# Will this change to a Trainium2 kernel pass its check?

The kernel runs 3 model parts in a row (vith, minicpm2, bitnet) on the 8 cores of one Trainium2 chip. It is written with Tile and Bass and kept as a source tree under src/, which a build step joins into one file. The check builds it, runs it in the instruction-level simulator with the race detector on, and compares the outputs with a reference. The source before the change passes.

## The change

~~~diff
--- a/src/common/norm.py
+++ b/src/common/norm.py
@@ -28,7 +28,7 @@
     nc, tiles, n = k.nc, x.shape[1], x.shape[2]
     sq, xg = (flat(k.sb[f"nm_{kind}_{tag}"], tiles, n) for kind in ("sq", "xg"))
     mean = k.bank(BANK, 128, n)
-    wait(nc.tensor, k.act, x16_at)
+    wait(nc.tensor, k.dve, x16_at)
     v = column_sums(k, mean, x16, range(tiles))
     wait(nc.vector, k.dve, x_at)
     wait(nc.vector, k.pe, v)
--- a/src/common/partial.py
+++ b/src/common/partial.py
@@ -1,6 +1,6 @@
 from src.common.matmul import pipeline
 from src.common.section import wait
-def project(k, part, out, tiles, lhs, rhs, steps, banks, reads):
+def project(k, part, out, tiles, lhs, rhs, steps, banks, reads, every=None):
     nc, w = k.nc, part.width
     view = out.rearrange("p r (t n) -> p r t n", n=w)
     each = min(4, 512 // part.count)
@@ -11,6 +11,6 @@
         wait(engine, k.pe, v)
         dst = view[:, :, cuts[g][0] : cuts[g][-1] + 1, :]
         return line, line.mark(copy(dst, ps.rearrange("p (t r n) -> p r t n", t=len(cuts[g]), n=w)))
-    yield from pipeline(k, groups, banks, take)
+    yield from pipeline(k, groups, banks, take, every)
     k.finish(pe=[*banks, *reads], dve=[*banks, *k.named(out)], act=[*banks, *k.named(out)])
 
--- a/src/common/residual.py
+++ b/src/common/residual.py
@@ -9,14 +9,11 @@
         mm = nc.tensor.matmul(ps, lhsT=k.sb["ident"][:], rhs=rs[:, r, :], start=r == 0, stop=r == CORES - 1)
     v = k.pe.mark(mm)
     wait(nc.vector, k.pe, v)
-    out = x if keep else copy16
-    v = k.dve.mark(nc.vector.scalar_tensor_tensor(out, ps.rearrange("p (t n) -> p t n", n=n), scale, x, op0=ALU.mult, op1=ALU.add))
-    k.finish(pe=[bank, "ident", *k.named(rs)], dve=[bank, *k.named(x, out)])
-    copied = 0
-    if keep and copy16 is not None:
-        wait(nc.scalar, k.dve, v)
-        copied = k.act.mark(nc.scalar.copy(copy16, x))
-        k.finish(act=k.named(x, copy16))
+    x_at = copy_at = 0
+    for out in ([copy16] if copy16 is not None else []) + ([x] if keep else []):
+        v = k.dve.mark(nc.vector.scalar_tensor_tensor(out, ps.rearrange("p (t n) -> p t n", n=n), scale, x, op0=ALU.mult, op1=ALU.add))
+        x_at, copy_at = (v, copy_at) if out is x else (x_at, v)
+    k.finish(pe=[bank, "ident", *k.named(rs)], dve=[bank, *k.named(x, *([copy16] if copy16 is not None else []))])
     yield
-    return v, copied
+    return x_at, copy_at
 
--- a/src/main.py
+++ b/src/main.py
@@ -14,7 +14,7 @@
     nc = tc.nc
     arena = Arena(nc, consts.ENTRIES + vectors.ENTRIES + norm.ENTRIES + vith.ENTRIES + minicpm2.ENTRIES + bitnet.ENTRIES, STAGES)
     k = Kernel(tc, ins, outs, arena)
-    k.dram = {"v_out": nc.dram_tensor("v_out", [512, 1280], BF16), "m_out": nc.dram_tensor("m_out", [512, 1536], BF16)}
+    k.dram = {"v_out": nc.dram_tensor("v_out", [512, 1280], BF16, addr_space="Shared"), "m_out": nc.dram_tensor("m_out", [512, 1536], BF16, addr_space="Shared")}
     receivers = [name for name in arena.sb if name.startswith(RECEIVERS)]
     with tc.manual_schedule(), exchange.opened(k, [*receivers, *k.dram.values()]):
         run(k, Stream(k, vith.LOADS + bitnet.KEYS + minicpm2.LOADS + bitnet.LOADS, STAGES))
--- a/src/minicpm2/mlp.py
+++ b/src/minicpm2/mlp.py
@@ -38,11 +38,11 @@
     k.dve.mark(k.nc.vector.memset(k.sb["m_wo2"][64:128, :], 0.0))
     k.finish(dve=["m_wdown", "m_wo2"])
     yield
-def down(k, part, lo=0, hi=TILES):
+def down(k, part, every=None):
     sb, n = k.sb, part.name
     yield from partial.project(
-        k, part, sb[f"m_part{n}"][:], range(lo, hi),
+        k, part, sb[f"m_part{n}"][:], range(TILES),
         lambda s, m: sb["m_wdown"][:, s, m * 128 : (m + 1) * 128], lambda s: sb[f"m_hid{n}"][:, s, :],
-        HID_TILES, BANKS, ["m_wdown", f"m_hid{n}"],
+        HID_TILES, BANKS, ["m_wdown", f"m_hid{n}"], every,
     )
 
--- a/src/schedule.py
+++ b/src/schedule.py
@@ -45,7 +45,7 @@
     weave(k, "v_down0", v_mlp.down(k, V0), (stream.beside(3), 0, 1))
     v_oproj.share(k, V0)
     weave(k, "v_up1", v_mlp.up(k, V1), (stream.beside(4), 0, 1))
-    weave(k, "v_down1", v_mlp.down(k, V1), (_v0_to_m(k), 0, 1), (stream.beside(2), 0, 1))
+    weave(k, "v_down1", v_mlp.down(k, V1, every=5), (_v0_to_m(k), 0, 1), (stream.beside(2), 0, 1))
     m_norms.share(k, A)
     m_norms.share(k, B)
     v_oproj.share(k, V1)
@@ -66,18 +66,19 @@
     m_norms.share(k, C)
     weave(k, "m_norm2a", m_norms.second(k, A), (m_norms.keep_input(k, C), 2, 1))
     m_norms.share(k, A)
-    weave(k, "m_qkvc", m_qkv.run(k, C), (stream.beside(6), 0, 1))
+    weave(k, "m_qkvc", m_qkv.run(k, C), (v_output.turn(k, V0, (6, 7)), 0, 1), (stream.beside(6), 0, 1))
+    v_output.store(k, V0)
     weave(k, "m_gatea", m_mlp.gate_up(k, A, every=12, lag=1), (m_attention.run(k, C, (0,)), 0, 1))
     weave(k, "m_downa", m_mlp.down(k, A), (m_attention.run(k, C, (1,)), 0, 1))
     m_oproj.share(k, A)
-    weave(k, "m_attnc2", m_attention.run(k, C, (2,)), (v_output.turn(k, V0, (0, 1)), 0, 1))
+    weave(k, "m_attnc2", m_attention.run(k, C, (2,)), (v_output.turn(k, V1, (0, 1)), 0, 1))
+    v_output.store(k, V1)
     k.stage = "m_c"
+    weave(k, "b_first", _a_to_bitnet(k))
+    b_norms.share(k)
     weave(k, "m_oprojc", m_oproj.run(k, C))
     m_oproj.share(k, C)
-    v_output.store(k, V0)
-    weave(k, "b_first", _a_to_bitnet(k))
-    b_norms.share(k)
-    weave(k, "m_attnb0", m_attention.run(k, B, (0, 1)), (v_output.turn(k, V1, (0, 1)), 1, 1), (m_output.turn(k, A, (0, 1)), 4, 1))
+    weave(k, "m_attnb0", m_attention.run(k, B, (0, 1)), (m_output.turn(k, A, (0, 1)), 3, 1))
 def _a_to_bitnet(k):
     yield from m_output.finish(k, A)
     yield from b_norms.first(k, k.dve.count)
@@ -87,7 +88,6 @@
     b_qkv.share(k)
     weave(k, "m_norm2c", m_norms.second(k, C), (b_norms.keep_input(k), 1, 1))
     m_norms.share(k, C)
-    v_output.store(k, V1)
     b_norms.slices(k)
     m_output.store(k, A)
     weave(k, "m_attnb2", m_attention.run(k, B, (2,)), (stream.beside(5), 0, 1))
--- a/src/vith/mlp.py
+++ b/src/vith/mlp.py
@@ -19,11 +19,11 @@
     yield from pipeline(k, groups, banks, take, lag=lag)
     nc.scalar.preload_act_table_set(LN_EXP)
     k.finish(pe=[*banks, "v_wup", f"v_hall{n}"], act=[*banks, "vec", f"v_hid{n}"])
-def down(k, part, lo=0, hi=TILES):
+def down(k, part, every=None):
     sb, n = k.sb, part.name
     yield from partial.project(
-        k, part, sb[f"v_part{n}"][:], range(lo, hi),
+        k, part, sb[f"v_part{n}"][:], range(TILES),
         lambda s, m: sb["v_wdown"][:, s, m * 128 : (m + 1) * 128], lambda s: sb[f"v_hid{n}"][:, s, :],
-        HID_TILES, BANKS, ["v_wdown", f"v_hid{n}"],
+        HID_TILES, BANKS, ["v_wdown", f"v_hid{n}"], every,
     )
 
~~~

## Review

The change reorders several weaves in src/schedule.py, moves a wait in src/common/norm.py from the activation counter to the vector counter, and alters src/common/residual.py. This read asks what order of stages and weaves the unchanged schedule has.

~~~text
$ cat -n src/schedule.py | sed -n '1,80p'
1	from src.bitnet import cache as b_cache, down as b_down, mix as b_mix, mlp as b_mlp, norms as b_norms, oproj as b_oproj, qkv as b_qkv, rope as b_rope, scores as b_scores, tables as b_tables
2	from src.common import consts, vectors
3	from src.common.matmul import warm
4	from src.common.parts import A, B, C, V0, V1
5	from src.common.section import weave
6	from src.minicpm2 import attention as m_attention, mlp as m_mlp, norms as m_norms, oproj as m_oproj, output as m_output, qkv as m_qkv, tables as m_tables
7	from src.vith import attention as v_attention, embed, mlp as v_mlp, norms as v_norms, oproj as v_oproj, output as v_output, qkv as v_qkv
8	STAGES = ["start", "v_qkv", "v_attn", "v_mlp", "m_ab", "m_c", "b_attn", "b_oproj", "b_mlp", "tail", "end"]
9	def _start(k, stream):
10	    embed.load(k)
11	    embed.load_vectors(k)
12	    weave(k, "vectors_clear", vectors.clear(k))
13	    consts.build(k)
14	    stream.now(3)
15	    vectors.load(k)
16	    weave(k, "embed", embed.turn(k))
17	    for half in (V0, V1):
18	        weave(k, f"v_first{half.name}", v_norms.first(k, half))
19	        v_norms.share(k, half)
20	    m_tables.load(k, k.nc.sync)
21	    b_tables.load(k, k.nc.sync)
22	    m_tables.build(k)
23	    weave(k, "vectors", vectors.turn(k, 3))
24	    for half in (V0, V1):
25	        weave(k, f"v_bias{half.name}", v_norms.add_bias(k, half, "vith_b_o"))
26	    weave(k, "warm_start", warm(k, 3, 1, 8))
27	def _vith(k, stream):
28	    k.stage = "v_qkv"
29	    weave(k, "v_qkv0", v_qkv.run(k, V0), (stream.beside(6), 0, 1))
30	    weave(k, "v_qkv1", v_qkv.run(k, V1), (stream.beside(6), 0, 1))
31	    weave(k, "m_tables", m_tables.turn(k))
32	    weave(k, "b_tables", b_tables.build(k))
33	    k.stage = "v_attn"
34	    weave(k, "v_attn0", v_attention.run(k, V0), (stream.beside(6), 0, 1), (warm(k, 0, 6, 3), 0, 1))
35	    weave(k, "v_oproj0", v_oproj.run(k, V0))
36	    v_oproj.share(k, V0)
37	    weave(k, "v_attn1", v_attention.run(k, V1), (stream.beside(2), 0, 1), (warm(k, 0, 6, 3), 0, 1))
38	    weave(k, "v_norm0", v_norms.second(k, V0), (v_oproj.run(k, V1), 0, 1))
39	    v_norms.share(k, V0)
40	    v_oproj.share(k, V1)
41	    weave(k, "b_keys", b_cache.turns(k, [(lo, min(60, lo + 8), 3 + i % 5, i % 2 == 0) for i, lo in enumerate(range(0, 60, 8))]), (m_mlp.clear(k), 4, 1))
42	    k.stage = "v_mlp"
43	    weave(k, "v_up0", v_norms.second(k, V1), (v_mlp.up(k, V0, banks=(0, 1, 3, 4), lag=3), 0, 1), (stream.beside(6), 0, 1))
44	    v_norms.share(k, V1)
45	    weave(k, "v_down0", v_mlp.down(k, V0), (stream.beside(3), 0, 1))
46	    v_oproj.share(k, V0)
47	    weave(k, "v_up1", v_mlp.up(k, V1), (stream.beside(4), 0, 1))
48	    weave(k, "v_down1", v_mlp.down(k, V1), (_v0_to_m(k), 0, 1), (stream.beside(2), 0, 1))
49	    m_norms.share(k, A)
50	    m_norms.share(k, B)
51	    v_oproj.share(k, V1)
52	def _v0_to_m(k):
53	    yield from v_output.finish(k, V0)
54	    for part in (A, B):
55	        yield from m_norms.first(k, part, k.dve.count)
56	def _v1_to_m(k):
57	    yield from v_output.finish(k, V1)
58	    yield from m_norms.first(k, C, k.dve.count)
59	def _minicpm2(k, stream):
60	    k.stage = "m_ab"
61	    weave(k, "m_qkva", warm(k, 3, 1, 8), (m_qkv.run(k, A), 0, 1), (m_norms.keep_input(k, A), 0, 1))
62	    weave(k, "m_attna", m_attention.run(k, A), (m_qkv.run(k, B), 0, 1), (stream.beside(5), 0, 1))
63	    weave(k, "m_oproja", m_oproj.run(k, A))
64	    m_oproj.share(k, A)
65	    weave(k, "m_firstc", _v1_to_m(k), (stream.beside(2), 0, 1), (m_norms.keep_input(k, B), 3, 1))
66	    m_norms.share(k, C)
67	    weave(k, "m_norm2a", m_norms.second(k, A), (m_norms.keep_input(k, C), 2, 1))
68	    m_norms.share(k, A)
69	    weave(k, "m_qkvc", m_qkv.run(k, C), (stream.beside(6), 0, 1))
70	    weave(k, "m_gatea", m_mlp.gate_up(k, A, every=12, lag=1), (m_attention.run(k, C, (0,)), 0, 1))
71	    weave(k, "m_downa", m_mlp.down(k, A), (m_attention.run(k, C, (1,)), 0, 1))
72	    m_oproj.share(k, A)
73	    weave(k, "m_attnc2", m_attention.run(k, C, (2,)), (v_output.turn(k, V0, (0, 1)), 0, 1))
74	    k.stage = "m_c"
75	    weave(k, "m_oprojc", m_oproj.run(k, C))
76	    m_oproj.share(k, C)
77	    v_output.store(k, V0)
78	    weave(k, "b_first", _a_to_bitnet(k))
79	    b_norms.share(k)
80	    weave(k, "m_attnb0", m_attention.run(k, B, (0, 1)), (v_output.turn(k, V1, (0, 1)), 1, 1), (m_output.turn(k, A, (0, 1)), 4, 1))
~~~

The read showed the order: V0 output is turned with m_attnc2 using banks 0 and 1, and stores follow later. The norm change makes the matrix engine wait on the vector counter. This read asks how src/common/norm.py uses x16_at, x_at and banks.

~~~text
$ cat -n src/common/norm.py | sed -n '1,80p'
1	from src.common.hw import ALU, BF16, CORES, F32, FN
2	from src.common.section import wait
3	BANK = 2
4	WIDE = 12 * 32
5	_LIVES = (("v0", "start", "v_mlp"), ("v1", "start", "v_mlp"), ("ma", "v_mlp", "m_ab"), ("mb", "v_mlp", "b_mlp"), ("mc", "m_ab", "b_attn"), ("b", "m_c", "end"))
6	ENTRIES = [
7	    (f"nm_{kind}_{name}", (128, size), dtype, first, last)
8	    for name, first, last in _LIVES
9	    for kind, size, dtype in (("sq", WIDE, BF16), ("xg", WIDE, F32), ("row", 64, F32))
10	]
11	def spread(ap, tiles):
12	    return ap.unsqueeze(1).broadcast_to([ap.shape[0], tiles, ap.shape[1]])
13	def along(ap, n):
14	    return ap.unsqueeze(2).broadcast_to([ap.shape[0], ap.shape[1], n])
15	def flat(buffer, tiles, n):
16	    return buffer[:, 0 : tiles * n].rearrange("p (t n) -> p t n", n=n)
17	def column_sums(k, ps, src, tiles):
18	    for i, t in enumerate(tiles):
19	        mm = k.nc.tensor.matmul(ps, lhsT=k.sb["ones"][:], rhs=src[:, t, :], start=i == 0, stop=i == len(tiles) - 1)
20	    return k.pe.mark(mm)
21	def rstd(k, row, ps, width, after):
22	    act = k.nc.scalar
23	    wait(act, k.pe, after)
24	    v = k.act.mark(act.activation(row, ps, FN.Ln, bias=k.sb["eps"][:], scale=1.0 / width))
25	    wait(act, k.act, v)
26	    return k.act.mark(act.activation(row, row, FN.Exp, scale=-0.5))
27	def center(k, tag, x, x16, gain, x_at=0, x16_at=0):
28	    nc, tiles, n = k.nc, x.shape[1], x.shape[2]
29	    sq, xg = (flat(k.sb[f"nm_{kind}_{tag}"], tiles, n) for kind in ("sq", "xg"))
30	    mean = k.bank(BANK, 128, n)
31	    wait(nc.tensor, k.act, x16_at)
32	    v = column_sums(k, mean, x16, range(tiles))
33	    wait(nc.vector, k.dve, x_at)
34	    wait(nc.vector, k.pe, v)
35	    v = k.dve.mark(nc.vector.scalar_tensor_tensor(xg, spread(mean, tiles), -1.0 / (128 * tiles), x, op0=ALU.mult, op1=ALU.add))
36	    wait(nc.scalar, k.dve, v)
37	    v = k.act.mark(nc.scalar.activation(sq, xg, FN.Square))
38	    wait(nc.vector, k.act, v)
39	    k.dve.mark(nc.vector.tensor_tensor(xg, xg, along(gain, n), op=ALU.mult))
40	    k.finish(pe=[BANK, "ones", *k.named(x16)], dve=[BANK, f"nm_xg_{tag}", *k.named(x, gain)], act=[f"nm_sq_{tag}", f"nm_xg_{tag}"])
41	    yield
42	    return v
43	def runs(tiles_of):
44	    out, first = [], 0
45	    for i in range(1, len(tiles_of) + 1):
46	        if i == len(tiles_of) or tiles_of[i] != tiles_of[i - 1] + 1:
47	            out.append((first, i, tiles_of[first]))
48	            first = i
49	    return out
50	def squares(k, tag, x, gain, tiles_of, x_at=0):
51	    nc, n = k.nc, x.shape[2]
52	    sq = flat(k.sb[f"nm_sq_{tag}"], x.shape[1], n)
53	    xg = flat(k.sb[f"nm_xg_{tag}"], len(tiles_of), n)
54	    wait(nc.scalar, k.dve, x_at)
55	    wait(nc.vector, k.dve, x_at)
56	    squared = k.act.mark(nc.scalar.activation(sq, x, FN.Square))
57	    for first, last, at in runs(tiles_of):
58	        v = k.dve.mark(nc.vector.tensor_tensor(xg[:, first:last, :], x[:, at : at + last - first, :], along(gain[:, first:last], n), op=ALU.mult))
59	    k.finish(act=[f"nm_sq_{tag}", *k.named(x)], dve=[f"nm_xg_{tag}", *k.named(x, gain)])
60	    yield
61	    return squared
62	def scale(k, tag, out, tiles_of, squared, bias=None):
63	    nc, n, tiles = k.nc, out.shape[2], out.shape[1]
64	    have = max(tiles_of) + 1
65	    sq, xg = flat(k.sb[f"nm_sq_{tag}"], have, n), flat(k.sb[f"nm_xg_{tag}"], tiles, n)
66	    row, ps = k.sb[f"nm_row_{tag}"][:, 0:n], k.bank(BANK, 128, n, col0=256)
67	    wait(nc.tensor, k.act, squared)
68	    v = column_sums(k, ps, sq, tiles_of)
69	    v = rstd(k, row, ps, 128 * len(tiles_of), v)
70	    wait(nc.vector, k.act, v)
71	    wait(nc.vector, k.dve, k.dve.count)
72	    if bias is None:
73	        k.dve.mark(nc.vector.tensor_tensor(out, xg, spread(row, tiles), op=ALU.mult))
74	    else:
75	        v = k.dve.mark(nc.vector.tensor_tensor(xg, xg, spread(row, tiles), op=ALU.mult))
76	        wait(nc.vector, k.dve, v)
77	        k.dve.mark(nc.vector.tensor_tensor(out, xg, along(bias, n), op=ALU.add))
78	    k.finish(pe=[BANK, "ones", f"nm_sq_{tag}"], act=[BANK, "eps", f"nm_row_{tag}"], dve=[f"nm_row_{tag}", f"nm_xg_{tag}", *k.named(out, *([bias] if bias is not None else []))])
79	    yield
~~~

The residual step now returns two vector counts instead of a vector and an activation count. This search asks which callers of residual and norm functions and which uses of x16_at appear in src.

~~~text
$ grep -rnE 'residual|x16_at|norm\.(run|start|apply|rms|layer|first|second)|copy16|copied|x_at' src
src/minicpm2/output.py:1:from src.common import exchange, norm, residual, rows
src/minicpm2/output.py:7:    yield from residual.add(k, k.sb[f"m_x{n}"][:], k.sb[f"m_rs{n}"][:], norm.BANK, scale=DAMP, copy16=k.sb[f"m_y{n}"][:], keep=False)
src/minicpm2/qkv.py:27:def _turn_values(k, part, bank, copied):
src/minicpm2/qkv.py:32:    wait(nc.tensor, k.act, copied)
src/minicpm2/qkv.py:50:    copied = k.act.mark(nc.scalar.copy(sb["m_vt"][:, part.cols], psv))
src/minicpm2/qkv.py:54:    wait(nc.tensor, k.act, copied)
src/minicpm2/qkv.py:61:    _turn_values(k, part, 0, copied)
src/minicpm2/norms.py:1:from src.common import exchange, norm, residual
src/minicpm2/norms.py:10:def first(k, part, x_at=0):
src/minicpm2/norms.py:12:    squared = yield from norm.squares(k, tag, _input(k, part), k.sb["vec"][:, column("minicpm2_g_a")], TILE_OF, x_at)
src/minicpm2/norms.py:23:    x_at, _ = yield from residual.add(k, x, sb[f"m_rs{n}"][:], norm.BANK, scale=DAMP)
src/minicpm2/norms.py:24:    squared = yield from norm.squares(k, tag, x, sb["vec"][:, column("minicpm2_g_m")], range(12), x_at)
src/common/norm.py:27:def center(k, tag, x, x16, gain, x_at=0, x16_at=0):
src/common/norm.py:31:    wait(nc.tensor, k.act, x16_at)
src/common/norm.py:33:    wait(nc.vector, k.dve, x_at)
src/common/norm.py:50:def squares(k, tag, x, gain, tiles_of, x_at=0):
src/common/norm.py:54:    wait(nc.scalar, k.dve, x_at)
src/common/norm.py:55:    wait(nc.vector, k.dve, x_at)
src/common/residual.py:3:def add(k, x, rs, bank, scale=1.0, copy16=None, keep=True):
src/common/residual.py:12:    out = x if keep else copy16
src/common/residual.py:15:    copied = 0
src/common/residual.py:16:    if keep and copy16 is not None:
src/common/residual.py:18:        copied = k.act.mark(nc.scalar.copy(copy16, x))
src/common/residual.py:19:        k.finish(act=k.named(x, copy16))
src/common/residual.py:21:    return v, copied
src/vith/output.py:1:from src.common import exchange, norm, residual, rows
src/vith/output.py:8:    yield from residual.add(k, k.sb[f"v_x{n}"][:], k.sb[f"v_rs{n}"][:], norm.BANK, copy16=k.sb[f"v_y{n}"][:], keep=False)
src/vith/norms.py:1:from src.common import exchange, norm, residual
src/vith/norms.py:20:    x_at, x16_at = yield from residual.add(k, x, sb[f"v_rs{n}"][:], norm.BANK, copy16=x16)
src/vith/norms.py:21:    squared = yield from norm.center(k, tag, x, x16, sb["vec"][:, column("vith_g_m")], x_at, x16_at)
src/bitnet/norms.py:9:def first(k, x_at=0):
src/bitnet/norms.py:10:    squared = yield from norm.squares(k, "b", k.sb["m_ya"][:], k.sb["vec"][:, column("bitnet_g_a")], TILE_OF, x_at)
~~~

Among the lines listed, src/vith/norms.py line 20 takes both counts from residual.add and line 21 passes them to norm.center, and src/minicpm2/norms.py line 23 keeps only the first. This read asks how src/vith/norms.py calls center elsewhere, whose wait for x16_at now uses the vector counter.

~~~text
$ cat -n src/vith/norms.py | sed -n '1,50p'
1	from src.common import exchange, norm, residual
2	from src.common.hw import ALU
3	from src.common.vectors import column
4	from src.vith.config import TILES
5	def share(k, part):
6	    exchange.gather(k, k.sb[f"v_hall{part.name}"][:], k.sb[f"v_h{part.name}"][:].rearrange("p t n -> p (t n)"))
7	def first(k, part):
8	    x, tag = k.sb["v_xperm"][:, :, part.slots], f"v{part.name}"
9	    squared = yield from norm.center(k, tag, x, x, k.sb["v_ga"][:])
10	    yield from norm.scale(k, tag, k.sb[f"v_h{part.name}"][:], range(TILES), squared, bias=k.sb["v_ba"][:])
11	def add_bias(k, part, name):
12	    x = k.sb[f"v_x{part.name}"]
13	    bias = norm.along(k.sb["vec"][:, column(name)], part.width)
14	    k.dve.mark(k.nc.vector.tensor_tensor(x[:], x[:], bias, op=ALU.add))
15	    k.finish(dve=[f"v_x{part.name}", "vec"])
16	    yield
17	def second(k, part):
18	    n, sb, tag = part.name, k.sb, f"v{part.name}"
19	    x, x16 = sb[f"v_x{n}"][:], sb[f"v_x16{n}"][:]
20	    x_at, x16_at = yield from residual.add(k, x, sb[f"v_rs{n}"][:], norm.BANK, copy16=x16)
21	    squared = yield from norm.center(k, tag, x, x16, sb["vec"][:, column("vith_g_m")], x_at, x16_at)
22	    yield from norm.scale(k, tag, sb[f"v_h{n}"][:], range(TILES), squared, bias=sb["vec"][:, column("vith_b_m")])
23	    yield from add_bias(k, part, "vith_b_down")
~~~

The read showed that src/vith/norms.py line 9 gives center no counts, so x_at and x16_at stay at zero, and line 21 is the call that passes both. The v_output.turn stages are moved by the change. This read asks which tiles, queues and reads src/vith/output.py uses in finish, turn, store and to_dram.

~~~text
$ cat -n src/vith/output.py | sed -n '1,40p'
1	from src.common import exchange, norm, residual, rows
2	from src.common.parts import A, B, C, V0
3	from src.vith.config import WIDTH
4	def _rows(k, part):
5	    return k.sb[f"rows{part.name}"][:, 0:WIDTH]
6	def finish(k, part):
7	    n = part.name
8	    yield from residual.add(k, k.sb[f"v_x{n}"][:], k.sb[f"v_rs{n}"][:], norm.BANK, copy16=k.sb[f"v_y{n}"][:], keep=False)
9	def turn(k, part, banks):
10	    yield from rows.turn(k, _rows(k, part), k.sb[f"v_y{part.name}"][:], banks)
11	def store(k, part):
12	    exchange.rows_everywhere(k, k.dram["v_out"][:, :], _rows(k, part), (A, B) if part is V0 else (C,))
13	def to_dram(k):
14	    k.nc.sync.dma_start(k.outs[0][:, :], k.dram["v_out"][:, :])
~~~

The change weaves turn on banks 6 and 7 into m_qkvc. This read asks which banks src/minicpm2/qkv.py uses and where it yields.

~~~text
$ cat -n src/minicpm2/qkv.py | sed -n '1,80p'
1	from src.common.hw import ALU
2	from src.common.section import wait
3	from src.minicpm2.config import DIM, PART_TILES, TILES, TILE_SIZES, TILE_STARTS
4	OUT = ("m_q01", "m_kq")
5	def _product(k, part, bank, rows, lo):
6	    h = k.sb[f"m_hall{part.name}"][:].rearrange("p r (t n) -> p r t n", n=part.width)
7	    ps = k.bank(bank, rows, part.count)
8	    for t in range(TILES):
9	        mm = k.nc.tensor.matmul(ps, lhsT=k.sb["m_wqkv"][:, t, lo : lo + rows], rhs=h[:, :, t, :], start=t == 0, stop=t == TILES - 1)
10	    return ps, k.pe.mark(mm)
11	def _first_term(k, part, i, ps, v):
12	    nc, sb, n = k.nc, k.sb, part.count
13	    wait(nc.scalar, k.pe, v)
14	    raw = k.act.mark(nc.scalar.copy(sb["m_raw"][:, i, 0:n], ps))
15	    wait(nc.vector, k.act, raw)
16	    t1 = k.dve.mark(nc.vector.scalar_tensor_tensor(sb["m_t1"][:, i, 0:n], ps, sb["m_scale"][:, i : i + 1], sb["m_cos"][:, part.cols], op0=ALU.mult, op1=ALU.mult))
17	    return raw, t1
18	def _cross_term(k, part, i, bank, raw):
19	    nc, sb, n = k.nc, k.sb, part.count
20	    ps = k.bank(bank, 128, n)
21	    wait(nc.tensor, k.act, raw)
22	    v = k.pe.mark(nc.tensor.matmul(ps, lhsT=sb["m_turn"][:], rhs=sb["m_raw"][:, i, 0:n], start=True, stop=True))
23	    wait(nc.vector, k.pe, v)
24	    v = k.dve.mark(nc.vector.scalar_tensor_tensor(sb["m_t2"][:, i, 0:n], ps, sb["m_scale"][:, i : i + 1], sb["m_sin"][:, part.cols], op0=ALU.mult, op1=ALU.mult))
25	    wait(nc.vector, k.dve, v)
26	    return k.dve.mark(nc.vector.tensor_tensor(sb[OUT[i]][:, part.cols], sb["m_t1"][:, i, 0:n], sb["m_t2"][:, i, 0:n], op=ALU.add))
27	def _turn_values(k, part, bank, copied):
28	    nc, sb = k.nc, k.sb
29	    tiles = PART_TILES[part.name]
30	    rows = TILE_SIZES[tiles[0]]
31	    ps = k.bank16(bank, rows, len(tiles) * DIM)
32	    wait(nc.tensor, k.act, copied)
33	    for i, c in enumerate(tiles):
34	        tr = nc.tensor.transpose(ps[:, i * DIM : (i + 1) * DIM], sb["m_vt"][:, TILE_STARTS[c] : TILE_STARTS[c] + rows], sb["ident"][0:DIM, 0:DIM])
35	    wait(nc.vector, k.pe, k.pe.mark(tr))
36	    k.dve.mark(nc.vector.tensor_copy(sb["m_v"][0:rows, tiles[0] : tiles[-1] + 1, :], ps.rearrange("p (c d) -> p c d", d=DIM)))
37	def run(k, part):
38	    nc, sb = k.nc, k.sb
39	    ps1, v = _product(k, part, 0, 128, 128)
40	    raw1, cos1 = _first_term(k, part, 1, ps1, v)
41	    yield
42	    ps0, v = _product(k, part, 1, 128, 0)
43	    raw0, cos0 = _first_term(k, part, 0, ps0, v)
44	    yield
45	    wait(nc.tensor, k.dve, cos1)
46	    turned1 = _cross_term(k, part, 1, 0, raw1)
47	    wait(nc.tensor, k.dve, cos0)
48	    psv, v = _product(k, part, 1, DIM, 256)
49	    wait(nc.scalar, k.pe, v)
50	    copied = k.act.mark(nc.scalar.copy(sb["m_vt"][:, part.cols], psv))
51	    yield
52	    wait(nc.tensor, k.dve, turned1)
53	    turned0 = _cross_term(k, part, 0, 0, raw0)
54	    wait(nc.tensor, k.act, copied)
55	    ps = k.bank(1, 128, part.count)
56	    v = k.pe.mark(nc.tensor.matmul(ps, lhsT=sb["swap"][0:64, :], rhs=sb["m_kq"][0:64, part.cols], start=True, stop=True))
57	    wait(nc.scalar, k.pe, v)
58	    k.act.mark(nc.scalar.copy(sb["m_k2"][64:128, part.cols], ps[64:128, :]))
59	    yield
60	    wait(nc.tensor, k.dve, turned0)
61	    _turn_values(k, part, 0, copied)
62	    k.finish(
63	        pe=[0, 1, f"m_hall{part.name}", "m_wqkv", "m_turn", "m_raw", "m_kq", "m_vt", "swap", "ident"],
64	        act=[0, 1, "m_raw", "m_vt", "m_k2"],
65	        dve=[0, 1, "m_t1", "m_t2", "m_q01", "m_kq", "m_v", "m_cos", "m_sin", "m_scale"],
66	    )
67	    yield
~~~

The change passes every=5 into pipeline for v_down1. This read asks how src/common/matmul.py uses every, lag and banks.

~~~text
$ cat -n src/common/matmul.py | sed -n '1,50p'
1	from src.common.section import wait
2	def pipeline(k, groups, banks, take, every=None, lag=0):
3	    assert lag < len(banks)
4	    pe, free, filled, issued = k.nc.tensor, {}, [], 0
5	    def evacuate():
6	        g, ps, count = filled.pop(0)
7	        free[banks[g % len(banks)]] = take(g, ps, count)
8	    for g, (rows, cols, products) in enumerate(groups):
9	        bank = banks[g % len(banks)]
10	        if bank in free:
11	            wait(pe, *free[bank])
12	        ps = k.bank(bank, rows, cols * len(products))
13	        for i, steps in enumerate(products):
14	            for s, (lhsT, rhs) in enumerate(steps):
15	                mm = pe.matmul(ps[:, i * cols : (i + 1) * cols], lhsT=lhsT, rhs=rhs, start=s == 0, stop=s == len(steps) - 1)
16	                issued += 1
17	                if every and issued % every == 0 and (s < len(steps) - 1 or i < len(products) - 1):
18	                    yield
19	        filled.append((g, ps, k.pe.mark(mm)))
20	        if len(filled) > lag:
21	            evacuate()
22	        yield
23	    while filled:
24	        evacuate()
25	def warm(k, bank, steps, count):
26	    for step in range(steps):
27	        for _ in range(count):
28	            mm = k.nc.tensor.matmul(k.bank(bank, 128, 512), lhsT=k.sb["ident"][:], rhs=k.sb["filler"][:], start=True, stop=True)
29	        k.pe.mark(mm)
30	        if step == steps - 1:
31	            k.finish(pe=[bank, "ident", "filler"])
32	        yield
~~~

The reads showed that m_qkv uses banks 0 and 1, and that pipeline yields inside a group when every is set. Hazards named: the rows tile of V1 now written in stage m_ab, bank clashes on 0, 1, 6, 7, the shared DRAM tensors, and the vector-counter wait. This search asks the stage ranges of rows tiles.

~~~text
$ grep -rnE 'rows|"[vm]_y|v_y|m_y|v_x16|v_x\b|f"v_x|v_rs|\("(m_ab|m_c)|"m_ab"|"m_c"' src
src/main.py:10:RECEIVERS = ("v_hall", "v_rs", "m_hall", "m_rs", "b_hall", "b_mine", "b_xs", "b_hidall", "b_outall", "m_rowsall")
src/minicpm2/output.py:1:from src.common import exchange, norm, residual, rows
src/minicpm2/output.py:3:def _rows(k, part):
src/minicpm2/output.py:4:    return k.sb[{"a": "m_rowsa", "b": "rows0", "c": "rows1"}[part.name]][0 : part.width, :]
src/minicpm2/output.py:7:    yield from residual.add(k, k.sb[f"m_x{n}"][:], k.sb[f"m_rs{n}"][:], norm.BANK, scale=DAMP, copy16=k.sb[f"m_y{n}"][:], keep=False)
src/minicpm2/output.py:9:    yield from rows.turn(k, _rows(k, part), k.sb[f"m_y{part.name}"][:], banks)
src/minicpm2/output.py:11:    exchange.rows_everywhere(k, k.dram["m_out"][:, :], _rows(k, part), (part,))
src/minicpm2/output.py:13:    rows = slice(parts[0].first, parts[-1].end)
src/minicpm2/output.py:14:    k.nc.sync.dma_start(k.outs[1][rows, :], k.dram["m_out"][rows, :])
src/minicpm2/output.py:16:    exchange.gather(k, k.sb["m_rowsall"][:], _rows(k, part))
src/minicpm2/output.py:17:    k.nc.sync.dma_start(k.outs[1][part.cols, :].rearrange("(r n) f -> n r f", n=part.width), k.sb["m_rowsall"][:])
src/minicpm2/tables.py:28:        k.act.mark(nc.scalar.copy(k.sb[("m_cos", "m_sin")[c]][:], ps))
src/minicpm2/plan.py:11:    ("m_wqkv", (128, TILES, PARTS), BF16, "v_qkv", "m_c"),
src/minicpm2/plan.py:17:    ("m_turn", (128, 128), BF16, "start", "m_c"),
src/minicpm2/plan.py:18:    ("m_scale", (128, 2), F32, "start", "m_c"),
src/minicpm2/plan.py:20:    ("m_cos", (128, TOKENS), BF16, "start", "m_c"),
src/minicpm2/plan.py:21:    ("m_sin", (128, TOKENS), BF16, "start", "m_c"),
src/minicpm2/plan.py:22:    ("m_raw", (128, 2, 256), BF16, "m_ab", "m_c"),
src/minicpm2/plan.py:23:    ("m_t1", (128, 2, 256), F32, "m_ab", "m_c"),
src/minicpm2/plan.py:24:    ("m_t2", (128, 2, 256), F32, "m_ab", "m_c"),
src/minicpm2/plan.py:25:    ("m_vt", (DIM, TOKENS), BF16, "m_ab", "m_c"),
src/minicpm2/plan.py:26:    ("m_q01", (128, TOKENS), BF16, "m_ab", "b_attn"),
src/minicpm2/plan.py:27:    ("m_kq", (128, TOKENS), BF16, "m_ab", "b_attn"),
src/minicpm2/plan.py:28:    ("m_k2", (128, TOKENS), BF16, "m_ab", "b_attn"),
src/minicpm2/plan.py:29:    ("m_v", (128, 5, DIM), BF16, "m_ab", "b_attn"),
src/minicpm2/plan.py:31:    ("m_stat", (128, 6, 4), F32, "m_ab", "b_attn"),
src/minicpm2/plan.py:32:    ("m_rowsall", (20, CORES, WIDTH), BF16, "tail", "end"),
src/minicpm2/plan.py:33:    ("m_rowsa", (12, WIDTH), BF16, "m_c", "end"),
src/minicpm2/plan.py:34:    ("rows0", (32, WIDTH), BF16, "m_ab", "end"),
src/minicpm2/plan.py:35:    ("rows1", (32, WIDTH), BF16, "m_ab", "end"),
src/minicpm2/plan.py:36:    ("m_gate", (128, 512), F32, "m_ab", "tail"),
src/minicpm2/plan.py:39:    "a": (("m_ab", "m_ab"), "m_ab", ("m_ab", "m_ab"), "m_c"),
src/minicpm2/plan.py:40:    "b": (("m_c", "b_attn"), "b_mlp", ("tail", "tail"), "tail"),
src/minicpm2/plan.py:41:    "c": (("m_ab", "m_ab"), "m_c", ("b_oproj", "b_mlp"), "tail"),
src/minicpm2/plan.py:47:        (f"m_x{_n}", (128, TILES, _w), F32, "m_ab", _out),
src/minicpm2/plan.py:48:        (f"m_h{_n}", (128, TILES, _w), BF16, "m_ab" if _n == "c" else "v_mlp", _mlp[0]),
src/minicpm2/plan.py:54:        (f"m_rs{_n}", (128, CORES, TILES * _w), BF16, {"a": "v_mlp", "b": "b_attn", "c": "m_ab"}[_n], _out),
src/minicpm2/plan.py:56:        (f"m_y{_n}", (128, TILES, _w), BF16, _out, "end"),
src/minicpm2/attention.py:8:def _score(k, j, at, rows):
src/minicpm2/attention.py:9:    sb, pe, end = k.sb, k.nc.tensor, at + rows
(138 lines in all)
~~~

The search answered that rows0 and rows1 both live from m_ab to end in src/minicpm2/plan.py lines 34 and 35, so V1 rows written in m_ab are inside the range; the list was cut before vith. This search asks the stage ranges of tiles in src/vith.

~~~text
$ grep -rnE ', "(start|v_qkv|v_attn|v_mlp|m_ab|m_c|b_attn|b_oproj|b_mlp|tail|end)"' src/vith
src/vith/plan.py:12:    ("v_wq", (128, TILES, MINE), BF16, "start", "v_qkv"),
src/vith/plan.py:13:    ("v_wk", (128, TILES, MINE), BF16, "start", "v_qkv"),
src/vith/plan.py:14:    ("v_wv", (128, TILES, MINE), BF16, "start", "v_qkv"),
src/vith/plan.py:15:    ("v_wo", (DIM, HEADS, WIDTH), BF16, "start", "v_attn"),
src/vith/plan.py:16:    ("v_wup", (128, TILES, HIDDEN), BF16, "start", "v_mlp"),
src/vith/plan.py:17:    ("v_wdown", (128, HID_TILES, WIDTH), BF16, "start", "v_mlp"),
src/vith/plan.py:18:    ("v_ga", (128, TILES), BF16, "start", "start"),
src/vith/plan.py:19:    ("v_ba", (128, TILES), BF16, "start", "start"),
src/vith/plan.py:20:    ("v_xtok", (OWN, WIDTH), BF16, "start", "start"),
src/vith/plan.py:21:    ("v_xperm", (128, TILES, OWN), BF16, "start", "start"),
src/vith/plan.py:22:    ("v_q", (DIM, HEADS, TOKENS), BF16, "v_qkv", "v_attn"),
src/vith/plan.py:23:    ("v_k", (DIM, HEADS, TOKENS), BF16, "v_qkv", "v_attn"),
src/vith/plan.py:24:    ("v_vt", (DIM, HEADS, TOKENS), BF16, "v_qkv", "v_qkv"),
src/vith/plan.py:25:    ("v_v", (128, 4, MINE), BF16, "v_qkv", "v_attn"),
src/vith/plan.py:26:    ("v_p", (128, 3, TOKENS), BF16, "v_attn", "v_attn"),
src/vith/plan.py:27:    ("v_stat", (128, 8, 4), F32, "v_attn", "v_attn"),
src/vith/plan.py:32:        (f"v_x{_n}", (128, TILES, _w), F32, "start", "m_ab"),
src/vith/plan.py:33:        (f"v_h{_n}", (128, TILES, _w), BF16, "start", "v_mlp"),
src/vith/plan.py:34:        (f"v_x16{_n}", (128, TILES, _w), BF16, "v_attn", "v_mlp"),
src/vith/plan.py:35:        (f"v_hall{_n}", (128, CORES, TILES * _w), BF16, "start", "v_mlp"),
src/vith/plan.py:36:        (f"v_pt{_n}", (128, HEADS, 4, _p.count), BF16, "v_attn", "v_attn"),
src/vith/plan.py:37:        (f"v_mix{_n}", (DIM, HEADS, _p.count), BF16, "v_attn", "v_attn"),
src/vith/plan.py:38:        (f"v_part{_n}", (128, CORES, TILES * _w), BF16, "v_attn", "v_mlp" if _p is V0 else "m_ab"),
src/vith/plan.py:39:        (f"v_rs{_n}", (128, CORES, TILES * _w), BF16, "start", "v_mlp" if _p is V0 else "m_ab"),
src/vith/plan.py:40:        (f"v_hid{_n}", (128, HID_TILES, _p.count), BF16, "v_mlp", "v_mlp"),
src/vith/plan.py:41:        (f"v_y{_n}", (128, TILES, _w), BF16, "v_mlp", "m_ab" if _p is V0 else "m_c"),
src/vith/plan.py:48:    Load("v_wv", _perm("vith_w_v"), "start"),
src/vith/plan.py:49:    Load("v_wq", _perm("vith_w_q"), "start"),
src/vith/plan.py:50:    Load("v_wk", _perm("vith_w_k"), "start"),
src/vith/plan.py:51:    Load("v_wo", _rows("vith_w_o", DIM), "start"),
src/vith/plan.py:52:    Load("v_wup", _rows("vith_w_up"), "start", cut=5),
src/vith/plan.py:53:    Load("v_wdown", _rows("vith_w_down"), "start", cut=5),
~~~

The tiles rows0 and rows1 live from m_ab to end, and v_y1 lives from v_mlp to m_c, which covers the moved turn. Another hazard weighs more: norm.center writes its mean into bank 2 behind the first vector count alone. This read asks which columns of the bank src/common/residual.py fills and reads.

~~~text
$ cat -n src/common/residual.py | sed -n '1,21p'
1	from src.common.hw import ALU, CORES
2	from src.common.section import wait
3	def add(k, x, rs, bank, scale=1.0, copy16=None, keep=True):
4	    nc, tiles, n = k.nc, x.shape[1], x.shape[2]
5	    size = tiles * n
6	    assert size <= 512, "one bank"
7	    ps = k.bank(bank, 128, size)
8	    for r in range(CORES):
9	        mm = nc.tensor.matmul(ps, lhsT=k.sb["ident"][:], rhs=rs[:, r, :], start=r == 0, stop=r == CORES - 1)
10	    v = k.pe.mark(mm)
11	    wait(nc.vector, k.pe, v)
12	    out = x if keep else copy16
13	    v = k.dve.mark(nc.vector.scalar_tensor_tensor(out, ps.rearrange("p (t n) -> p t n", n=n), scale, x, op0=ALU.mult, op1=ALU.add))
14	    k.finish(pe=[bank, "ident", *k.named(rs)], dve=[bank, *k.named(x, out)])
15	    copied = 0
16	    if keep and copy16 is not None:
17	        wait(nc.scalar, k.dve, v)
18	        copied = k.act.mark(nc.scalar.copy(copy16, x))
19	        k.finish(act=k.named(x, copy16))
20	    yield
21	    return v, copied
~~~

The residual product fills bank 2 from column 0, and both vector reads in the changed version take it from there, while center's mean begins at the same column. A woven stage could still order them. This read asks which waits v_mlp.up puts on the matrix engine in its first step in v_up0.

~~~text
$ cat -n src/vith/mlp.py | sed -n '1,32p'
1	from src.common import partial
2	from src.common.hw import FN, LN_EXP
3	from src.common.matmul import pipeline
4	from src.common.section import wait
5	from src.common.vectors import column
6	from src.vith.config import HID_TILES, TILES
7	BANKS = (0, 1)
8	def up(k, part, lo=0, hi=HID_TILES, banks=BANKS, lag=0):
9	    nc, sb, n = k.nc, k.sb, part.name
10	    h = sb[f"v_hall{n}"][:].rearrange("p r (t n) -> p r t n", n=part.width)
11	    b0 = column("vith_b_up").start
12	    groups = [(128, part.count, [[(sb["v_wup"][:, t, m * 128 : (m + 1) * 128], h[:, :, t, :]) for t in range(TILES)]]) for m in range(lo, hi)]
13	    def take(g, ps, v):
14	        m = lo + g
15	        if g == 0:
16	            nc.scalar.preload_act_table_set("gelu_apprx_tanh_and_others")
17	        wait(nc.scalar, k.pe, v)
18	        return k.act, k.act.mark(nc.scalar.activation(sb[f"v_hid{n}"][:, m, :], ps, FN.Gelu_apprx_tanh, bias=sb["vec"][:, b0 + m : b0 + m + 1]))
19	    yield from pipeline(k, groups, banks, take, lag=lag)
20	    nc.scalar.preload_act_table_set(LN_EXP)
21	    k.finish(pe=[*banks, "v_wup", f"v_hall{n}"], act=[*banks, "vec", f"v_hid{n}"])
22	def down(k, part, lo=0, hi=TILES):
23	    sb, n = k.sb, part.name
24	    yield from partial.project(
25	        k, part, sb[f"v_part{n}"][:], range(lo, hi),
26	        lambda s, m: sb["v_wdown"][:, s, m * 128 : (m + 1) * 128], lambda s: sb[f"v_hid{n}"][:, s, :],
27	        HID_TILES, BANKS, ["v_wdown", f"v_hid{n}"],
28	    )
~~~

The last read answered that v_mlp.up, on its first step in v_up0, puts no wait for the vector counter on the matrix engine. The bank 2 hazard therefore stays open and decides the forecast. The question for the check is whether the race detector reports a matrix write into bank 2 against the second vector read.

## Verdict

1. The change drops the activation copy in residual.add. In the call from second in src/vith/norms.py, two vector instructions now read the same PSUM product: first into copy16, then into x. Copying first keeps the values right.
2. Before: residual.py lines 13 to 18 and norm.py line 31 chained vector read, activation copy, matrix wait. The mean product in norm.center therefore followed the only vector read of the residual product in that bank.
3. Now: vith/norms.py line 21 passes x16_at, the count of the first vector instruction, and the matrix engine waits for that count alone. The second has the next count.
4. Weighing most: residual.py line 7 places the product in bank 2 (BANK, norm.py line 3) from column 0, and norm.py line 30 places the mean at column 0 of that bank. The mean product can overwrite columns which the second instruction still reads.
5. In v_up0, v_mlp.up issues its first group between them, but pipeline with lag=3 adds no vector wait there. The line 33 wait stands on the vector engine, so it does not hold the matrix engine.
6. rows0, rows1 and v_y1 cover m_ab, and m_qkv uses banks 0 and 1 against 6 and 7, so those are closed. Shared DRAM stays open, as do attention's banks with V1's turn, the moved b_first, and every=5 in v_down1.

Forecast: data race.

## The check

~~~text
tile_stack_vith_minicpm2_bitnet.py: 50 modules, 1653 lines
E   concourse.bass_interp.WorkerRaceCondition: Worker process crashed during simulation: 2 (exit code 1), 3 (exit code 1), 4 (exit code 1), 7 (exit code 1), 8 (exit code 1)
E   Worker 2 raised bass_rust.PsumBankConflict: PSUM bank conflict (core 1): DVE READ(bank2) and the earlier PE WRITE(bank2) both use PSUM bank 2, partitions 0-31, and nothing orders them: the earlier instruction is PE instruction #337 and engine DVE is only synchronized with PE instructions through #325. Two engines may not access one 2048-byte PSUM bank within the same 32-partition quadrant at the same time, reads included and whether or not their bytes overlap (here partitions 0-127 on PE and 0-127 on DVE): the bank is one single-ported RAM per partition and the hardware does not arbitrate. On trn2 the NEFF runs to completion and NRT reports TRAINIUM_NC_ERROR_TYPE_PSUM_COLLISION (NRT_EXEC_COMPLETED_WITH_ERR, code 1004), a colliding read can return corrupted data and a colliding Activation or DVE write is mostly dropped; measured for every pairing of a PE write, an Activation read or write and a DVE read or write in one block, clean across quadrants and across banks. Order the two with a semaphore wait, or put them on different banks. (neuron-cc's scheduler fences such pairs, in a 
E   Prior Instruction I-1052 :  PE Matmult out=[dt.float32@bank2_set:[[512, 128], [1, 32]]] in=[dt.bfloat16@timed_kernel/v_x160_140_set+224:[[320, 128], [1, 32]], dt.bfloat16@timed_kernel/ones_97_set:[[128, 128], [1, 128]]] start_tensor_calc=False stop_tensor_calc=False tile_size=(128, 128) tile_position=(0, 0)  layer=timed_kernel
E   Current Instruction I-1037 : DVE TensorScalarPtr out=[dt.float32@timed_kernel/v_x0_138_set:[[320, 128], [1, 320]]] in=[dt.float32@bank2_set:[[512, 128], [1, 320]], 1, dt.float32@timed_kernel/v_x0_138_set:[[320, 128], [1, 320]]] op0=AluOpType.mult reverse0=False op1=AluOpType.add reverse1=False apply_transpose=False is_tensor_scalar_addr=False is_scalar_tensor_tensor=True is_tensor_tensor_scan=False negate_second_output=False  update:S[dve1]++1 layer=timed_kernel
E   Prior WRITE AP: PhysicalAccessPattern(ap=[[512, 128], [1, 32]], offset=0, dtype=dt.float32, dynamic_ap_info=None, memref='bank2', memsetref='bank2_set', shape_register=None, bass_ap=None)
E   Current READ AP: PhysicalAccessPattern(ap=[[512, 128], [1, 320]], offset=0, dtype=dt.float32, dynamic_ap_info=None, memref='bank2', memsetref='bank2_set', shape_register=None, bass_ap=None)
E   Prior Instruction Traceback:
E     File "test_sim_stack_vith_minicpm2_bitnet.py", line 1161, in test_tile_stack_vith_minicpm2_bitnet
E       _rtest()
E     File "test_sim_stack_vith_minicpm2_bitnet.py", line 867, in test_tile_stack_vith_minicpm2_bitnet
E       _ret = tile_stack_vith_minicpm2_bitnet_kernel(tc, ins, outs)
E     File "src/main.py:20, in tile_stack_vith_minicpm2_bitnet_kernel
E       schedule__run(k, common_stream__Stream(k, vith_plan__LOADS + bitnet_plan__KEYS + minicpm2_plan__LOADS + bitnet_plan__LOADS, schedule__STAGES))
E     File "src/schedule.py:131, in schedule__run
E       schedule___vith(k, stream)
E     File "src/schedule.py:38, in schedule___vith
E       common_section__weave(k, "v_norm0", vith_norms__second(k, common_parts__V0), (vith_oproj__run(k, common_parts__V1), 0, 1))
E     File "src/common/section.py:35, in common_section__weave
E       for i, _ in enumerate(main):
E     File "src/vith/norms.py:21, in vith_norms__second
E       squared = yield from common_norm__center(k, tag, x, x16, sb["vec"][:, common_vectors__column("vith_g_m")], x_at, x16_at)
E     File "src/common/norm.py:32, in common_norm__center
E       v = common_norm__column_sums(k, mean, x16, range(tiles))
E     File "src/common/norm.py:19, in common_norm__column_sums
E       mm = k.nc.tensor.matmul(ps, lhsT=k.sb["ones"][:], rhs=src[:, t, :], start=i == 0, stop=i == len(tiles) - 1)
E   Current Instruction Traceback:
E     File "test_sim_stack_vith_minicpm2_bitnet.py", line 1161, in test_tile_stack_vith_minicpm2_bitnet
E       _rtest()
E     File "test_sim_stack_vith_minicpm2_bitnet.py", line 867, in test_tile_stack_vith_minicpm2_bitnet
E       _ret = tile_stack_vith_minicpm2_bitnet_kernel(tc, ins, outs)
E     File "src/main.py:20, in tile_stack_vith_minicpm2_bitnet_kernel
E       schedule__run(k, common_stream__Stream(k, vith_plan__LOADS + bitnet_plan__KEYS + minicpm2_plan__LOADS + bitnet_plan__LOADS, schedule__STAGES))
E     File "src/schedule.py:131, in schedule__run
E       schedule___vith(k, stream)
E     File "src/schedule.py:38, in schedule___vith
E       common_section__weave(k, "v_norm0", vith_norms__second(k, common_parts__V0), (vith_oproj__run(k, common_parts__V1), 0, 1))
E     File "src/common/section.py:35, in common_section__weave
E       for i, _ in enumerate(main):
E     File "src/vith/norms.py:20, in vith_norms__second
E       x_at, x16_at = yield from common_residual__add(k, x, sb[f"v_rs{n}"][:], common_norm__BANK, copy16=x16)
E     File "src/common/residual.py:14, in common_residual__add
E       v = k.dve.mark(nc.vector.scalar_tensor_tensor(out, ps.rearrange("p (t n) -> p t n", n=n), scale, x, op0=common_hw__ALU.mult, op1=common_hw__ALU.add))
E   (The other workers' errors are in this exception's `raised`, and on stderr.)
1 failed
~~~

## Finding the cause

The check answered yes: worker 2, core 1, stopped with PsumBankConflict on bank 2, a matrix write of the mean in norm.py line 19 against the vector read that writes v_x0, in residual.py line 14, within v_norm0. This patch makes the matrix engine wait for the later of the two vector counts. The question is whether the kernel then passes.

PsumBankConflict names bank 2: a matrix write of 32 columns, the mean product in column_sums (norm.py line 19), against the vector read of 320 columns that writes v_x0 (residual.py line 14). The change issues two vector instructions on that product: the first writes copy16 and gives count x16_at, the second writes x and gives the next count, x_at. The changed wait in norm.center, line 31, holds the matrix engine for x16_at alone, so the mean product may start while the second instruction still reads bank 2. Before the change the activation copy waited for the vector instruction that read the bank, and the matrix engine waited for that copy. Dropping that chain opened the conflict.

~~~diff
--- a/src/common/norm.py
+++ b/src/common/norm.py
@@ -28,7 +28,7 @@
     nc, tiles, n = k.nc, x.shape[1], x.shape[2]
     sq, xg = (flat(k.sb[f"nm_{kind}_{tag}"], tiles, n) for kind in ("sq", "xg"))
     mean = k.bank(BANK, 128, n)
-    wait(nc.tensor, k.dve, x16_at)
+    wait(nc.tensor, k.dve, max(x_at, x16_at))
     v = column_sums(k, mean, x16, range(tiles))
     wait(nc.vector, k.dve, x_at)
     wait(nc.vector, k.pe, v)
~~~

The bank 2 conflict should disappear, since the mean product then starts after both vector reads. The kernel likely passes; Shared DRAM, the moved output turns and every=5 in v_down1 remain less examined and could still show another fault.

~~~text
tile_stack_vith_minicpm2_bitnet.py: 50 modules, 1653 lines
Relative error of output 0 in the simulator: 3.357e-03
Relative error of output 1 in the simulator: 3.805e-03
Relative error of output 2 in the simulator: 6.495e-03
1 passed
~~~

## Why

In the changed src/common/residual.py, the call from second in src/vith/norms.py issues two vector instructions that read the residual product in PSUM bank 2: the first writes copy16, the second writes x. In src/common/norm.py, center made the matrix engine wait for x16_at, the first one's count, before writing the mean into the same bank. The failing run reported PsumBankConflict in v_norm0, between the mean's matrix write and the vector read that writes v_x0, with nothing ordering them. Waiting for max(x_at, x16_at) was the patch's one edit, and the kernel passed with the rest of the change in place. In these runs, center's mean product after residual.add failed where its wait covered one of two vector reads of the residual product, and held where all were covered, directly or through the activation copy.

Read before the verdict: src/schedule.py:1-80, src/common/norm.py:1-80, src/vith/norms.py:1-50, src/vith/output.py:1-40, src/minicpm2/qkv.py:1-80, src/common/matmul.py:1-50, src/common/residual.py:1-21, src/vith/mlp.py:1-32.
